# Will this change to a Trainium2 kernel pass its check?

The kernel runs 3 model parts in a row (pythia1b, helium, granmoe) on the 8 cores of one Trainium2 chip. It is written with Tile and Bass and kept as a source tree under src/, which a build step joins into one file. The check builds it, runs it in the instruction-level simulator with the race detector on, and compares the outputs with a reference. The source before the change passes.

## The change

~~~diff
--- a/src/granmoe/finish.py
+++ b/src/granmoe/finish.py
@@ -23,5 +23,7 @@
     k.hold(k.pe, arrival(k, "z"))
     out = k.a.f32(bank, P, 256)
     k.hold(k.dve, add_parts(k, out, k.a["recv_z"]))
-    k.done("dve", k.dve.scalar_tensor_tensor(k.a["g_out"], out, RESIDUAL, k.a["g_rows"], ALU.mult, ALU.add))
+    k.hold(k.dve, k.residual_kept)
+    k.decoded = k.done("dve", k.dve.scalar_tensor_tensor(k.a["g_out"], out, RESIDUAL, k.a["g_rows"], ALU.mult, ALU.add))
+    k.release(bank, k.decoded)
 
--- a/src/schedule.py
+++ b/src/schedule.py
@@ -32,12 +32,12 @@
         section.finish("rows_h1", *k.pieces_h[1])
         section.finish("recv_z", k.part_z)
         section.finish("g_rows", k.residual_kept)
+        section.finish("g_out", k.decoded)
     stored(k, "rows_b", store.prompt_b)
     stored(k, "rows_a", store.prompt_a)
     stored(k, "rows_h0", store.helium_0)
     stored(k, "rows_h1", store.helium_1)
     with k.open("final"):
-        g_finish.rows(k, 0)
         exchange.all_sent(k)
     store.decoded(k)
 def finish_first(k, section):
@@ -142,7 +142,8 @@
     g_finish.residual(k, 7)
     take(rows)
     to_root(k, 1)
-    g_body.warm(k, 4)
+    g_body.warm(k, 3)
+    g_finish.rows(k, 0)
 def to_root(k, n):
     piece = row_transfer(k.a[f"rows_h{n}"][:, :OWN], k.a[f"rows_h{n}"])
     exchange.to_root(k, [exchange.Job(f"rows_h{n}", [piece], k.pieces_h[n], from_root=False)])
~~~

## Review

The diff moves g_finish.rows from the section "final" in src/schedule.py to the end of an earlier function and adds a wait and a bank release, with the done mark that was already there now kept as k.decoded. Which sections, tiles and marks stand around both places in src/schedule.py?

~~~text
$ cat -n src/schedule.py | sed -n '1,80p'
1	from src.common import consts, exchange, store, vectors
2	from src.common.exchange import arrival, row_transfer, sent
3	from src.common.kit import take
4	from src.common.shapes import OWN
5	from src.granmoe import body as g_body
6	from src.granmoe import finish as g_finish
7	from src.granmoe import load as g_load
8	from src.granmoe import prepare
9	from src.granmoe import project
10	from src.helium import body as h_body
11	from src.helium import load as h_load
12	from src.helium import norm as h_norm
13	from src.pythia1b import finish, load, norm, prompt, second
14	def run(k):
15	    with k.open("constants", ends=("pool",)) as section:
16	        consts.emit(k)
17	        section.finish("ones", k.ones_made)
18	        norm.constants(k)
19	        prepare.constants(k)
20	    with k.open("first") as section:
21	        layer_one(k)
22	        finish_first(k, section)
23	    with k.open("middle") as section:
24	        forget_first(k)
25	        layer_two(k)
26	        finish_middle(k, section)
27	    with k.open("second") as section:
28	        forget_middle(k)
29	        layer_three(k, *end_of_layer_two(k))
30	        section.finish("rows_a", k.pieces_a[-1])
31	        section.finish("rows_h0", *k.pieces_h[0])
32	        section.finish("rows_h1", *k.pieces_h[1])
33	        section.finish("recv_z", k.part_z)
34	        section.finish("g_rows", k.residual_kept)
35	    stored(k, "rows_b", store.prompt_b)
36	    stored(k, "rows_a", store.prompt_a)
37	    stored(k, "rows_h0", store.helium_0)
38	    stored(k, "rows_h1", store.helium_1)
39	    with k.open("final"):
40	        g_finish.rows(k, 0)
41	        exchange.all_sent(k)
42	    store.decoded(k)
43	def finish_first(k, section):
44	    section.finish("recv_y", k.scaled)
45	    section.finish_loads("w_gate")
46	    finish_banks(k, section, *range(8))
47	    section.finish("h_sq0", k.square_sums)
48	    section.finish("x w_v w_q w_k h_a h_m w_up", k.up_done)
49	    section.finish("w_o w_down hid_a hid_b mix_t", k.down_done)
50	    section.finish("send_p", k.parts_kept)
51	    section.finish("recv_p fold_tmp own_b", k.folded_b)
52	    section.finish("x_own x_a x_b", k.residual_turned)
53	    section.finish("piece rows_b", k.pieces_b[-1])
54	    section.finish("k_past", k.keys_read)
55	    section.finish("keys_t", k.keys_repeated)
56	    section.finish("f_q f_k f_v", k.weights_folded)
57	    section.finish("y_last", k.kept)
58	    section.finish("g_x g_mix", k.cleared)
59	    section.finish("rows_2", k.small["biases"].now())
60	    section.finish_others(k.up_done)
61	    section.finish_loads("h_up_lo h_up_hi h_down g_wo")
62	def finish_middle(k, section):
63	    section.finish("h_hid h_root h_tmp0 h_tmp1", k.joined[-1])
64	    section.finish("h_down recv_x", k.now("pe"))
65	    finish_banks(k, section, 2, 3, 4, 0)
66	    section.finish("w_gate h_up_lo h_up_hi recv_y", k.gate_up_done)
67	    section.finish("h_sq0", k.root_summed)
68	    section.finish("send_x", k.shared)
69	    section.finish("send_h", k.now("dve"), k.now("act"))
70	    section.finish("recv_z", k.parts_cleared)
71	    section.finish_others(k.gate_up_done)
72	def finish_banks(k, section, *numbers):
73	    for n in numbers:
74	        section.finish(f"bank{n}", *k.banks[n].free)
75	def forget_first(k):
76	    k.residual_turned = k.square_sums = k.cleared = k.keys_repeated = None
77	def forget_middle(k):
78	    k.joined, k.parts_cleared = [None] * len(k.joined), None
79	def stored(k, rows, out, *after):
80	    with k.open(rows) as section:
~~~

Lines 27-42 of src/schedule.py show section "second" finishing rows_a to g_rows, then four stored sections, then "final". Open candidates: g_out's place, residual_kept and the recv_z arrival. What runs before the new g_finish.rows in the rest of the file?

~~~text
$ cat -n src/schedule.py | sed -n '79,158p'
79	def stored(k, rows, out, *after):
80	    with k.open(rows) as section:
81	        store.rows_landed(k, section, rows, *after)
82	    out(k)
83	def layer_one(k):
84	    for sp_half, act_half in zip(load.prompt(k, 0), load.prompt(k, 1)):
85	        k.stream.load(k.sp, *sp_half)
86	        k.stream.load(k.act, *act_half)
87	    vectors.load_gains(k)
88	    vectors.load_small(k)
89	    k.stream.feed(load.projections(k) + load.up(k) + load.out(k))
90	    vectors.load_own(k)
91	    k.stream.feed(g_load.projections(k) + g_load.keys(k))
92	    prompt.projections(k, prompt.front(k))
93	    k.stream.feed(h_load.gate(k), k.k_filled)
94	    prompt.attention_and_up(k)
95	    k.hold(k.pool, k.softmax_done)
96	    project.clear(k)
97	    second.up_first_half(k, range(2))
98	    second.prepare_on_dve(k)
99	    take(second.down(k, "b", range(16)))
100	    second.send_parts(k, "b")
101	    second.turn_keys(k)
102	    second.up_first_half(k, range(2, 8))
103	    second.gather_half_b(k)
104	    up = h_load.up_low(k)
105	    k.stream.feed(up[:3], sent(k, "part_b"))
106	    k.stream.feed(up[3:], arrival(k, "y"), sent(k, "y"))
107	    k.stream.feed(h_load.up_high(k) + h_load.down(k) + g_load.output(k), k.up_done)
108	    prepare.repeat_keys(k)
109	    project.keep_residual(k)
110	    half_a = second.down(k, "a", range(16))
111	    take(half_a, 6)
112	    k.pieces_b = second.turn_rows(k, "b", k.folded_b)
113	    second.send_rows(k, "b", *k.pieces_b, arrival(k, "y"))
114	    prepare.load_library(k)
115	    for n in range(2):
116	        take(half_a, 2)
117	        h_norm.squares(k, n)
118	    take(half_a)
119	    second.send_parts(k, "a", arrival(k, "y"))
120	    h_norm.scale_input(k)
121	    h_norm.add_squares(k)
122	def layer_two(k):
123	    h_body.gate_and_up(k)
124	    exchange.signal(k, "gated", "recv_h0 recv_h1 rows_h0 rows_h1", k.gate_up_done)
125	    h_body.decoded_parts(k)
126	    exchange.gather(k, "x", k.a["send_x"], k.a["recv_x"], k.shared, arrival(k, "read"))
127	def end_of_layer_two(k):
128	    k.stream.feed(g_load.values(k))
129	    folded_a, sort = finish.fold(k, "a"), prepare.sort_values(k)
130	    take(sort, 3)
131	    take(h_body.down_lane(k, 0))
132	    h_body.send_lane(k, 0)
133	    lane_1 = h_body.down_lane(k, 1)
134	    take(lane_1, 2)
135	    second.rows_a(k, folded_a)
136	    return lane_1, sort
137	def layer_three(k, lane_1, sort):
138	    rows = g_body.decode(k, lane_1, sort)
139	    exchange.to_root(k, [g_finish.parts(k)])
140	    take(rows, 1)
141	    to_root(k, 0)
142	    g_finish.residual(k, 7)
143	    take(rows)
144	    to_root(k, 1)
145	    g_body.warm(k, 4)
146	def to_root(k, n):
147	    piece = row_transfer(k.a[f"rows_h{n}"][:, :OWN], k.a[f"rows_h{n}"])
148	    exchange.to_root(k, [exchange.Job(f"rows_h{n}", [piece], k.pieces_h[n], from_root=False)])
~~~

What does src/granmoe/finish.py do in rows, residual and the sends of part z?

~~~text
$ cat -n src/granmoe/finish.py | sed -n '1,60p'
1	from src.common.exchange import Job, arrival
2	from src.common.fold import add_parts
3	from src.common.kit import ALU
4	from src.common.shapes import P
5	from src.granmoe.config import PADDED, RESIDUAL, SEQS
6	def residual(k, bank):
7	    k.bank(bank)
8	    out = k.a.bf16(bank, P, 2, 128)
9	    for i in range(4):
10	        for j in range(2):
11	            last = k.pe.transpose(out[PADDED * i : PADDED * (i + 1), j, :], k.a["g_x"][:, 2 * i + j, :], k.a["ident"])
12	    k.hold(k.dve, k.done("pe", last))
13	    k.residual_kept = k.done("dve", k.dve.tensor_copy(k.a["g_rows"].rearrange("p (q j) -> p j q", j=2), out))
14	    k.release(bank, k.residual_kept)
15	def parts(k):
16	    transfers = []
17	    for first in (0, 2 * PADDED):
18	        rows = slice(first, first + PADDED + SEQS)
19	        transfers.append((lambda rank, rows=rows: k.a["recv_z"][rows, rank, :], k.a["recv_z"][rows, 0, :]))
20	    return Job("z", transfers, (k.part_z,), from_root=False)
21	def rows(k, bank):
22	    k.bank(bank)
23	    k.hold(k.pe, arrival(k, "z"))
24	    out = k.a.f32(bank, P, 256)
25	    k.hold(k.dve, add_parts(k, out, k.a["recv_z"]))
26	    k.done("dve", k.dve.scalar_tensor_tensor(k.a["g_out"], out, RESIDUAL, k.a["g_rows"], ALU.mult, ALU.add))
~~~

Line 22 of src/granmoe/finish.py opens the bank, line 23 makes pe wait for arrival z, and line 26 writes g_out from g_rows on dve. Hazards: g_out bytes shared with live tiles, g_rows or recv_z lost, pe or dve queue blocked. Where are g_out, g_rows and recv_z named in src/?

~~~text
$ grep -rnE 'g_out|g_rows|recv_z|part_z|decoded|residual_kept' src
src/schedule.py:33:        section.finish("recv_z", k.part_z)
src/schedule.py:34:        section.finish("g_rows", k.residual_kept)
src/schedule.py:42:    store.decoded(k)
src/schedule.py:70:    section.finish("recv_z", k.parts_cleared)
src/schedule.py:125:    h_body.decoded_parts(k)
src/common/store.py:18:def decoded(k):
src/common/store.py:20:        (k.act, k.sp)[i // 2].dma_start(out=k.outs[2][:, 256 * i : 256 * i + 256], in_=k.a["g_out"][PADDED * i : PADDED * i + SEQS, :])
src/granmoe/body.py:25:    k.part_z = attend.output(k, 6, mixed)
src/granmoe/plan.py:18:    ("recv_z", "w3", 32768, (P, 8, 256), BF16, "gate_up", "final"),
src/granmoe/plan.py:35:    ("g_rows", "w1", SMALL + 3584, (P, 256), F32, "hdown", "final"),
src/granmoe/plan.py:36:    ("g_out", "w1", SMALL + 4608, (P, 256), BF16, "hdown", "final"),
src/granmoe/finish.py:13:    k.residual_kept = k.done("dve", k.dve.tensor_copy(k.a["g_rows"].rearrange("p (q j) -> p j q", j=2), out))
src/granmoe/finish.py:14:    k.release(bank, k.residual_kept)
src/granmoe/finish.py:19:        transfers.append((lambda rank, rows=rows: k.a["recv_z"][rows, rank, :], k.a["recv_z"][rows, 0, :]))
src/granmoe/finish.py:20:    return Job("z", transfers, (k.part_z,), from_root=False)
src/granmoe/finish.py:25:    k.hold(k.dve, add_parts(k, out, k.a["recv_z"]))
src/granmoe/finish.py:26:    k.done("dve", k.dve.scalar_tensor_tensor(k.a["g_out"], out, RESIDUAL, k.a["g_rows"], ALU.mult, ALU.add))
src/granmoe/prepare.py:39:    k.parts_cleared = k.settle("pool", k.pool.memset(k.a["recv_z"], 0.0))
src/granmoe/attend.py:77:    kept = k.done("act", k.act.copy(k.a["recv_z"][:, 0, :], out))
src/helium/body.py:23:def decoded_parts(k):
~~~

src/granmoe/plan.py line 36 declares g_out in w1 with marks hdown to final, and line 18 recv_z in w3. Which tiles are declared near them?

~~~text
$ cat -n src/granmoe/plan.py | sed -n '1,37p'
1	from src.common.arena import BF16, F32
2	from src.common.shapes import P
3	from src.granmoe.config import COLUMNS, HEAD, LANES, NEW, PADDED, PAIRS, ROWS, SEQS, TILES
4	SMALL = 8192
5	BUFFERS = [
6	    ("k_past", "act", 36864, (ROWS, SEQS, LANES * HEAD), BF16, "front", "up"),
7	    ("v_stage", "w3", 8192, (ROWS, SEQS, LANES * HEAD), BF16, "gate_up", "decode"),
8	    ("v_past", "w3", 20480, (ROWS, LANES, SEQS * HEAD), BF16, "hdown", "decode"),
9	    ("g_wq", "act", 49152, (P, TILES, 2 * HEAD), BF16, "front", "down_b"),
10	    ("g_wk", "act", 51200, (P, TILES, HEAD), BF16, "front", "down_b"),
11	    ("g_wv", "act", 52224, (P, TILES, HEAD), BF16, "front", "down_b"),
12	    ("f_tmp", "act", 53248, (P, 2, TILES * HEAD), F32, "front", "down_b"),
13	    ("g_wo", "w2", 28672, (P, 2, 1024), BF16, "down_a", "final"),
14	    ("keys_t", "act", 49152, (P, PAIRS, COLUMNS), BF16, "up", "decode"),
15	    ("f_q", "act", 57984, (P, TILES, 2, 2 * HEAD), BF16, "front", "decode"),
16	    ("f_k", "act", 62080, (P, TILES, 2 * HEAD), BF16, "front", "decode"),
17	    ("f_v", "act", 64128, (P, TILES, 2 * HEAD), BF16, "front", "decode"),
18	    ("recv_z", "w3", 32768, (P, 8, 256), BF16, "gate_up", "final"),
19	    ("g_trig", "const", 3264, (P, 2, 32), BF16, "front", "final"),
20	    ("row_trig", "const", 1472, (1, 2, 32), BF16, "front", "front"),
21	    ("parity", "const", 2816, (P, PAIRS, 2, 2), F32, "front", "final"),
22	    ("pick_new", "const", 3008, (NEW + 1, P), BF16, "front", "final"),
23	    ("g_x", "const", 3392, (P, TILES, PADDED), BF16, "up", "decode"),
24	    ("g_sq", "w1", SMALL + 512, (P, TILES, SEQS), BF16, "hdown", "decode"),
25	    ("g_root", "w1", SMALL + 896, (P, SEQS), F32, "hdown", "decode"),
26	    ("g_mask", "w1", SMALL + 992, (P, PAIRS, 2, 2), F32, "hdown", "decode"),
27	    ("g_q", "w1", SMALL + 1184, (P, PAIRS, 2, 2), BF16, "hdown", "decode"),
28	    ("g_ktmp", "w1", SMALL + 1280, (P, PAIRS, 2), F32, "hdown", "decode"),
29	    ("g_v", "w1", SMALL + 1376, (P, SEQS), F32, "hdown", "decode"),
30	    ("g_top", "w1", SMALL + 1472, (P, 2, 48), F32, "hdown", "decode"),
31	    ("g_diff", "w1", SMALL + 1856, (P, LANES, 48), F32, "hdown", "decode"),
32	    ("g_p", "w1", SMALL + 2624, (P, LANES, 48), BF16, "hdown", "decode"),
33	    ("g_tmp", "w1", SMALL + 3008, (P, 3, 48), F32, "hdown", "decode"),
34	    ("g_mix", "const", 3904, (P, 16, 2, 2), BF16, "up", "decode"),
35	    ("g_rows", "w1", SMALL + 3584, (P, 256), F32, "hdown", "final"),
36	    ("g_out", "w1", SMALL + 4608, (P, 256), BF16, "hdown", "final"),
37	]
~~~

The arrival hold on pe is not yet resolved. Which semaphores and counts do arrival, sent, to_root and all_sent of src/common/exchange.py use?

~~~text
$ cat -n src/common/exchange.py | sed -n '1,69p'
1	from typing import NamedTuple
2	from concourse.libnrt import PhysicalAddress
3	from concourse.replica_groups import get_dma_mask_from_physical, logical_to_physical_core_id
4	from src.common.order import Mark
5	from src.common.shapes import CORES, OWN
6	NODE_CORES, ALL_ENGINES = 128, 16
7	class Port:
8	    def __init__(self, k, name):
9	        self.arrived, self.sent = (k.tc.alloc_semaphore(f"{kind}_{name}") for kind in ("arrived", "sent"))
10	        self.total, self.own = 0, k.pool.remote_dma_broadcast_local_sem_inc
11	def _open(k, name, after):
12	    port = k.ports[name] = Port(k, name)
13	    k.hold(k.pool, *after)
14	    return port
15	def _send(k, name, out, in_, after, **pattern):
16	    port = _open(k, name, after)
17	    inst = k.pool.remote_dma_broadcast_einops(out, in_, port.arrived, port.sent, **pattern)
18	    port.total = inst.ins.remote_sem_inc()
19	class Job(NamedTuple):
20	    name: str
21	    transfers: list
22	    after: tuple
23	    from_root: bool = True
24	def to_root(k, jobs):
25	    ports = [Port(k, job.name) for job in jobs]
26	    for port, job in zip(ports, jobs):
27	        senders = range(0 if job.from_root else 1, CORES)
28	        port.total, port.own = sum(_engines(r) for r in senders) * len(job.transfers), ALL_ENGINES * len(job.transfers)
29	        k.ports[job.name] = port
30	    for arm in k.pool.switch_core_id(n=NODE_CORES):
31	        rank = arm.logical % CORES
32	        root = PhysicalAddress.from_phys(logical_to_physical_core_id(arm.logical - rank))
33	        mask = get_dma_mask_from_physical(arm.pa.phys, root.phys)
34	        assert mask.bit_count() == _engines(rank)
35	        for port, job in zip(ports, jobs):
36	            for mark in job.after:
37	                k.pool.wait_ge(mark.sem, mark.value)
38	            sent = 0
39	            if rank or job.from_root:
40	                for to, source in job.transfers:
41	                    k.pool.remote_dma(to(rank), source, port.arrived, port.sent, root.pnc, root.rid, mask)
42	                    sent += _engines(rank)
43	            if rank:
44	                k.pool.sem_inc(port.arrived, port.total)
45	            if sent < port.own:
46	                k.pool.sem_inc(port.sent, port.own - sent)
47	def all_sent(k):
48	    for name in k.ports:
49	        k.hold(k.pool, sent(k, name))
50	def _engines(rank):
51	    return ALL_ENGINES if rank < CORES // 2 else 8
52	def arrival(k, name):
53	    return Mark(k.ports[name].arrived, k.ports[name].total, None)
54	def sent(k, name):
55	    return Mark(k.ports[name].sent, k.ports[name].own, None)
56	def signal(k, name, buffers, *after):
57	    port = _open(k, name, after)
58	    inst = k.pool.remote_sem_update_broadcast(port.arrived, port.sent, release=[k.a[buffer] for buffer in buffers.split()])
59	    port.total = inst.ins.remote_sem_inc()
60	def scatter(k, name, send, recv, *after):
61	    _send(k, name, recv, send, after, rearrange="R p S t -> S p R t")
62	def lane_of(ap, lane):
63	    return ap.rearrange("p (i j) t -> p j i t", j=2)[:, lane]
64	def both_lanes(ap):
65	    return ap.rearrange("p (i j) t -> p i (j t)", j=2)
66	def gather(k, name, mine, every, *after):
67	    _send(k, name, every, mine, after, repeat="R p f -> S p R f")
68	def row_transfer(piece, rows):
69	    return lambda rank: rows[:, rank * OWN : (rank + 1) * OWN], piece
~~~

Line 145 of src/schedule.py warms after to_root, and decode is called at line 138. In which order does src/granmoe/body.py use the banks?

~~~text
$ cat -n src/granmoe/body.py | sed -n '1,31p'
1	from src.common.kit import take
2	from src.common.warm import warm_wide
3	from src.granmoe import attend, project
4	from src.helium import body as h_body
5	from src.helium import finish as h_finish
6	def decode(k, lane_1, sort):
7	    k.act.preload_act_table_set("natural_log_exp_and_others")
8	    lane_0 = h_finish.fold(k)
9	    squared = project.inputs(k, 6)
10	    take(lane_1, 2)
11	    project.root(k, 5, squared)
12	    project.keep(k, 7, project.products(k, 7))
13	    take(sort)
14	    take(lane_1, 2)
15	    found = attend.top(k, 6, attend.scores(k, 6))
16	    take(lane_1)
17	    h_body.send_lane(k, 1)
18	    powers = attend.powers(k, 6, found)
19	    warm(k, 2)
20	    take(lane_0, 2)
21	    attend.sums(k, (5, 7), powers)
22	    mixed = attend.mix(k, 1)
23	    take(lane_0)
24	    warm(k, 1)
25	    k.part_z = attend.output(k, 6, mixed)
26	    warm(k, 4)
27	    rows = h_finish.rows(k, (2, 3), 5)
28	    take(rows, 1)
29	    return rows
30	def warm(k, count):
31	    warm_wide(k, count, 0, k.a["g_wo"][:, 0, :512])
~~~

Line 25 of src/granmoe/finish.py calls add_parts. Which engine and which tiles does src/common/fold.py use for it?

~~~text
$ cat -n src/common/fold.py | sed -n '1,34p'
1	from src.common.kit import ALU
2	from src.common.shapes import CORES, P
3	def add_parts(k, out, recv):
4	    for r in range(CORES):
5	        last = k.pe.matmul(out, k.a["ident"], recv[:, r, :], start=r == 0, stop=r == CORES - 1)
6	    return k.done("pe", last)
7	def sum_parts(k, recv):
8	    width = recv.shape[-1]
9	    tmp = k.a["fold_tmp"][:, :, :width]
10	    pairs = recv.rearrange("p (q r) t -> p q r t", r=2)
11	    k.hold(k.dve, k.now("dve"))
12	    yield k.settle("dve", k.dve.tensor_tensor(tmp, pairs[:, 0], pairs[:, 1], ALU.add))
13	    for q in range(2, CORES // 2):
14	        yield k.settle("dve", k.dve.tensor_tensor(tmp, tmp, pairs[:, q], ALU.add))
15	    yield k.settle("dve", k.dve.tensor_tensor(tmp[:, 0, :], tmp[:, 0, :], tmp[:, 1, :], ALU.add))
16	def to_rows(k, own, pieces, bank, engines, *ready):
17	    n, one = pieces[0][0].stop - pieces[0][0].start, len(set(engines)) == 1
18	    banks = [bank if one else bank + m for m in range(len(pieces))]
19	    for b in set(banks):
20	        k.bank(b)
21	    k.hold(k.pe, *ready)
22	    outs = [k.a.bf16(bank, n, len(pieces), 2, P)[:, m] if one else k.a.bf16(banks[m], n, 2, P) for m in range(len(pieces))]
23	    turned, marks = [], []
24	    for (tokens, _), out in zip(pieces, outs):
25	        for j in range(2):
26	            last = k.pe.transpose(out[:, j, :], own[:, j, tokens], k.a["ident"])
27	        turned.append(k.done("pe", last))
28	    for m, (_, piece) in enumerate(pieces):
29	        on, copy = (k.dve, k.dve.tensor_copy) if engines[m] == "dve" else (k.act, k.act.copy)
30	        k.hold(on, turned[-1 if one else m])
31	        marks.append(k.done(engines[m], copy(piece.rearrange("p (q j) -> p j q", j=2), outs[m])))
32	    for b in set(banks):
33	        k.release(b, marks[-1] if one else marks[banks.index(b)])
34	    return marks
~~~

Hazards: (a) pe reads slot 0 of recv_z on the root, where lines 39 and 43 of src/common/exchange.py skip the root and arrival z need not cover the root's act copy; (b) bytes of g_out; (c) pe queue. What surrounds line 77 of src/granmoe/attend.py?

~~~text
$ cat -n src/granmoe/attend.py | sed -n '22,79p'
22	    over_lanes = k.dve.tensor_reduce(top[:, 0, :], out.rearrange("p l n -> p n l"), axis=mybir.AxisListType.X, op=ALU.max)
23	    k.hold(k.pool, k.done("dve", over_lanes))
24	    return k.done("pool", k.pool.partition_all_reduce(top[:, 1, :], top[:, 0, :], P, bass_isa.ReduceOp.max))
25	def powers(k, bank, found):
26	    out, diff = k.a.f32(bank, P, LANES, 48), k.a["g_diff"]
27	    k.hold(k.dve, found)
28	    every = k.a["g_top"][:, 1, :].unsqueeze(1).broadcast_to([P, LANES, 48])
29	    subtracted = k.done("dve", k.dve.tensor_tensor(diff, out, every, ALU.subtract))
30	    k.release(bank, subtracted)
31	    k.hold(k.act, subtracted)
32	    return k.done("act", k.act.activation(k.a["g_p"], diff, ACT.Exp, scale=SCORE_SCALE))
33	def sums(k, banks, powers):
34	    for bank in banks:
35	        k.bank(bank)
36	    k.hold(k.pe, powers)
37	    p, total, new = k.a["g_p"], k.a.f32(banks[0], P, 48), k.a.f32(banks[1], P, 48)
38	    for lane in range(LANES):
39	        rows = rows_of(lane)
40	        last = k.pe.matmul(total, k.a["ones"][:rows, :], p[:rows, lane, :], start=lane == 0, stop=lane == LANES - 1)
41	    summed = k.done("pe", last)
42	    weighed = k.done("pe", k.pe.matmul(new, k.a["pick_new"], p[: NEW + 1, LANES - 1, :], start=True, stop=True))
43	    tmp = k.a["g_tmp"]
44	    k.hold(k.dve, summed)
45	    k.settle("dve", k.dve.reciprocal(tmp[:, 0, :], total))
46	    k.dve.tensor_tensor(tmp[:, 0, :], tmp[:, 0, :], k.a["parity"].rearrange("p r a g -> p (r a g)"), ALU.mult)
47	    k.hold(k.dve, weighed)
48	    v = k.a["g_v"].unsqueeze(2).broadcast_to([P, SEQS, 2])
49	    both = k.dve.tensor_tensor(tmp[:, 1, :].rearrange("p (t g) -> p t g", g=2), new.rearrange("p (t g) -> p t g", g=2), v, ALU.mult)
50	    ready = k.done("dve", both)
51	    for bank in banks:
52	        k.release(bank, ready)
53	def mix(k, bank):
54	    k.bank(bank)
55	    k.hold(k.pe, *k.values_made)
56	    out, p = k.a.f32(bank, P, 48), k.a["g_p"]
57	    for pair in range(PAIRS):
58	        for lane in range(LANES):
59	            v, weights = k.a["v_past"][:, lane, P * pair : P * (pair + 1)], p[:ROWS, lane, 4 * pair : 4 * pair + 4]
60	            last = k.pe.matmul(out[:, 4 * pair : 4 * pair + 4], v, weights, start=lane == 0, stop=lane == LANES - 1)
61	    tmp = k.a["g_tmp"]
62	    k.hold(k.dve, k.done("pe", last), k.now("dve"))
63	    added = k.settle("dve", k.dve.tensor_tensor(tmp[:, 2, :], tmp[:, 1, :], out, ALU.add))
64	    k.release(bank, added)
65	    mixed = k.a["g_mix"][:, :PAIRS].rearrange("p r a g -> p (r a g)")
66	    return k.done("dve", k.dve.tensor_tensor(mixed, tmp[:, 2, :], tmp[:, 0, :], ALU.mult))
67	def output(k, bank, mixed):
68	    k.bank(bank)
69	    k.hold(k.pe, mixed)
70	    out = k.a.f32(bank, P, 256)
71	    for i in range(4):
72	        for g in range(2):
73	            weights = k.a["g_mix"][:, :, :, g].rearrange("p r a -> p (r a)")
74	            rows, w = out[PADDED * i : PADDED * (i + 1), :], k.a["g_wo"][:, g, 256 * i : 256 * i + 256]
75	            last = k.pe.matmul(rows, weights, w, start=g == 0, stop=g == 1)
76	    k.hold(k.act, k.done("pe", last))
77	    kept = k.done("act", k.act.copy(k.a["recv_z"][:, 0, :], out))
78	    k.release(bank, kept)
79	    return kept
~~~

Hazard (a) needs the pe waits that follow the copy into recv_z. Which marks does pe wait for in src/helium/finish.py, and on which engine are they set?

~~~text
$ cat -n src/helium/finish.py | sed -n '1,39p'
1	from src.common.exchange import arrival
2	from src.common.fold import sum_parts
3	from src.common.kit import ALU
4	from src.common.shapes import CORES, HALF, OWN, P
5	ROWS = 96
6	def _piece(k, n, lane):
7	    return k.a[f"rows_h{n}"][:, :OWN].rearrange("p (q j) -> p j q", j=2)[:, lane, :]
8	def fold(k):
9	    k.hold(k.dve, arrival(k, "part_h0"))
10	    yield from sum_parts(k, k.a["recv_h0"])
11	    own = k.dve.tensor_tensor(k.a["own_h"], k.a["fold_tmp"][:, 0, :HALF], k.a["own_b"][:, 0, :], ALU.add)
12	    k.folded_h = k.done("dve", own)
13	def rows(k, banks, bank):
14	    k.pieces_h = [(), ()]
15	    _sum_and_turn(k, 0, banks[0])
16	    yield
17	    k.bank(bank)
18	    k.hold(k.pe, k.folded_h)
19	    out = k.a.bf16(bank, ROWS, 2, P)
20	    for n in range(2):
21	        last = k.pe.transpose(out[:, n, :], k.a["own_h"][:, ROWS * n : ROWS * (n + 1)], k.a["ident"])
22	    k.hold(k.act, k.done("pe", last))
23	    for n in range(2):
24	        k.pieces_h[n] += (k.done("act", k.act.copy(_piece(k, n, 0), out[:, n, :])),)
25	    k.release(bank, k.pieces_h[1][0])
26	    yield
27	    _sum_and_turn(k, 1, banks[1])
28	    yield
29	def _sum_and_turn(k, n, bank):
30	    k.bank(bank)
31	    k.hold(k.pe, arrival(k, "part_h1"))
32	    out, tokens = k.a.f32(bank, ROWS, P), slice(ROWS * n, ROWS * (n + 1))
33	    k.pe.matmul(out, k.a["own_b"][:, 1, tokens], k.a["ident"], start=True, stop=False, skip_group_check=True)
34	    for r in range(CORES):
35	        last = k.pe.matmul(out, k.a["recv_h1"][:, r, tokens], k.a["ident"], start=False, stop=r == CORES - 1, skip_group_check=True)
36	    k.hold(k.act, k.done("pe", last))
37	    kept = k.done("act", k.act.copy(_piece(k, n, 1), out))
38	    k.pieces_h[n] += (kept,)
39	    k.release(bank, kept)
~~~

Hazard (b) asks who shares bytes with g_out at w1 offset 12800, which is 8192 plus 4608, for 512 bytes. Which plan lines of src/ place a buffer in w1?

~~~text
$ grep -rnE '\("[a-z_0-9]+", "w1"' src
src/pythia1b/plan.py:4:    ("x", "w1", 0, (P, 3, 2048), BF16, "front", "front"),
src/pythia1b/plan.py:5:    ("w_v", "w1", 12288, (P, 2, 2048), BF16, "front", "qk"),
src/pythia1b/plan.py:6:    ("w_q", "w1", 20480, (P, 2, 2048), BF16, "front", "qk"),
src/pythia1b/plan.py:7:    ("w_k", "w1", 28672, (P, 2, 2048), BF16, "front", "qk"),
src/pythia1b/plan.py:8:    ("h_a", "w1", 36864, (P, TILES, T), BF16, "front", "qk"),
src/pythia1b/plan.py:9:    ("h_m", "w1", 49280, (P, TILES, T), BF16, "front", "up"),
src/granmoe/plan.py:24:    ("g_sq", "w1", SMALL + 512, (P, TILES, SEQS), BF16, "hdown", "decode"),
src/granmoe/plan.py:25:    ("g_root", "w1", SMALL + 896, (P, SEQS), F32, "hdown", "decode"),
src/granmoe/plan.py:26:    ("g_mask", "w1", SMALL + 992, (P, PAIRS, 2, 2), F32, "hdown", "decode"),
src/granmoe/plan.py:27:    ("g_q", "w1", SMALL + 1184, (P, PAIRS, 2, 2), BF16, "hdown", "decode"),
src/granmoe/plan.py:28:    ("g_ktmp", "w1", SMALL + 1280, (P, PAIRS, 2), F32, "hdown", "decode"),
src/granmoe/plan.py:29:    ("g_v", "w1", SMALL + 1376, (P, SEQS), F32, "hdown", "decode"),
src/granmoe/plan.py:30:    ("g_top", "w1", SMALL + 1472, (P, 2, 48), F32, "hdown", "decode"),
src/granmoe/plan.py:31:    ("g_diff", "w1", SMALL + 1856, (P, LANES, 48), F32, "hdown", "decode"),
src/granmoe/plan.py:32:    ("g_p", "w1", SMALL + 2624, (P, LANES, 48), BF16, "hdown", "decode"),
src/granmoe/plan.py:33:    ("g_tmp", "w1", SMALL + 3008, (P, 3, 48), F32, "hdown", "decode"),
src/granmoe/plan.py:35:    ("g_rows", "w1", SMALL + 3584, (P, 256), F32, "hdown", "final"),
src/granmoe/plan.py:36:    ("g_out", "w1", SMALL + 4608, (P, 256), BF16, "hdown", "final"),
src/helium/plan.py:5:    ("w_gate", "w1", 0, (P, 8, 2 * HIDDEN), BF16, "attend", "gate_up"),
src/helium/plan.py:6:    ("h_up_lo", "w1", 28160, (P, 6, 2 * HIDDEN), BF16, "attend", "gate_up"),
src/helium/plan.py:7:    ("h_up_hi", "w1", 49280, (P, 2, 2 * HIDDEN), BF16, "down_a", "gate_up"),
src/helium/plan.py:22:    ("rows_h0", "w1", 0, (96, 2048), BF16, "hdown", "final"),
src/helium/plan.py:23:    ("rows_h1", "w1", 4096, (96, 2048), BF16, "hdown", "final"),
~~~

Hazard (a) so far: the pe waits of rows in src/helium/finish.py lines 13-39 are bank marks, arrival part_h1 and folded_h, none of them the copy of line 77. Which banks does down_lane use in src/helium/body.py?

~~~text
$ cat -n src/helium/body.py | sed -n '1,38p'
1	from src.common import exchange
2	from src.common.exchange import arrival, sent
3	from src.granmoe import prepare
4	from src.helium import down, gate_up, norm
5	from src.helium.config import HID_TILES
6	ROOT_BANK = 1
7	DOWN_BANKS = (2, 3, 4, 0)
8	def gate_and_up(k):
9	    k.joined, k.gated = [None] * HID_TILES, [None] * HID_TILES
10	    k.act.preload_act_table_set("natural_log_exp_and_others")
11	    prepare.clear_parts(k)
12	    for f in range(HID_TILES):
13	        gate_up.product(k, f, 0)
14	        if f == 1:
15	            norm.root(k, ROOT_BANK)
16	            k.act.preload_act_table_set("silu_and_others")
17	            exchange.signal(k, "read", "recv_x", k.root_summed)
18	    for f in range(HID_TILES):
19	        filled = gate_up.product(k, f, 1)
20	        gate_up.scale(k, f, filled)
21	        gate_up.join(k, f)
22	    k.gate_up_done = k.now("pe")
23	def decoded_parts(k):
24	    k.hold(k.act, sent(k, "part_a"))
25	    k.hold(k.dve, sent(k, "part_a"))
26	    down.last_tokens(k, ROOT_BANK, range(6))
27	    down.product(k, 0, DOWN_BANKS[-1], range(6))
28	    filled = down.last_tokens(k, ROOT_BANK, range(6, 7))
29	    down.keep_last(k, ROOT_BANK, filled)
30	    down.keep_part(k, 0, DOWN_BANKS[-1], down.product(k, 0, DOWN_BANKS[-1], range(6, 7)))
31	def down_lane(k, lane):
32	    for n, d in enumerate(range(2 - lane, 16, 2)):
33	        bank = DOWN_BANKS[(n + 7 * lane) % 4]
34	        down.keep_part(k, d, bank, down.product(k, d, bank, range(HID_TILES)))
35	        yield
36	def send_lane(k, lane):
37	    send = exchange.lane_of(k.a["send_h"], lane)
38	    exchange.scatter(k, f"part_h{lane}", send, k.a[f"recv_h{lane}"], k.now("act"), arrival(k, "gated"))
~~~

src/helium/body.py frees banks 2, 3, 4 and 0 before part_z. Hazard (a) is therefore unclosed on the root. Does the check report the read of recv_z slot 0?

## Verdict

1. The change moves g_finish.rows from section final into section second, after warm(3). recv_z stays finished at part_z, g_rows at residual_kept.
2. Before, add_parts read recv_z in a later section, so Tile made pe wait for part_z, the act copy into slot 0 (attend.py 77).
3. Now pe waits for arrival z (granmoe/finish.py 23). On cores other than the root, the pool waits for part_z and then increments arrived itself (exchange.py 36-44), so the copy is ordered. On the root, rank 0, the condition of line 43 fails, so line 44 is skipped, and from_root is False: arrived z comes from ranks 1-7, which says nothing of the root's own act copy.
4. Later pe waits do not replace it: banks 2, 3 and 0 were freed by down_lane (body.py 14 and 16), bank 5 and 7 by sums on dve (attend.py 50-52), folded_h by line 23, all traced before part_z; arrival part_h1 comes from a send at body.py 17. Bank 6, freed by part_z, is not reopened. Slot 0 on the root is unordered: this weighs most and fires.
5. Closed: g_out, w1 12800-13312, meets w_gate, finished in middle, and ends clear of g_rows (11776-12800) and rows_h1 (4096-8192). The g_rows read waits for residual_kept. The pool sends z before pe waits, so no cycle.
6. Open but light: final now holds pool waits alone.

Forecast: data race.

## The check

~~~text
tile_stack_pythia1b_helium_granmoe.py: 42 modules, 1706 lines
E   concourse.bass_interp.WorkerRaceCondition: Worker process crashed during simulation: 1 (exit code 1)
E   Worker 1 raised bass_rust.RaceCondition: Single-core race (core 0)
E   READ(timed_kernel/recv_z_2869) without proper synchronization with prior op WRITE(timed_kernel/recv_z_2869) which is Activation instruction #143, but this READ is only synchronized with Activation instructions through #142.
E   Prior Instruction I-4647 : ACT TensorCopy wait:S[count_pool]>=15 out=[dt.bfloat16@timed_kernel/recv_z_2869_set:[[2048, 128], [1, 256]]] in=[dt.float32@bank6_set:[[512, 128], [1, 256]]]  update:S[count_act]++1 layer=timed_kernel
E   Current Instruction I-6750 :  PE Matmult wait:S[count_pool]>=15 out=[dt.float32@bank0_set:[[512, 128], [1, 256]]] in=[dt.bfloat16@timed_kernel/recv_z_2869_set:[[2048, 128], [1, 256]], dt.bfloat16@timed_kernel/ident_99_set:[[128, 128], [1, 128]]] start_tensor_calc=True stop_tensor_calc=False tile_size=(128, 128) tile_position=(0, 0)  layer=timed_kernel
E   Prior WRITE AP: PhysicalAccessPattern(ap=[[2048, 128], [1, 256]], offset=0, dtype=dt.bfloat16, dynamic_ap_info=None, memref='timed_kernel/recv_z_2869', memsetref='timed_kernel/recv_z_2869_set', shape_register=None, bass_ap=None)
E   Current READ AP: PhysicalAccessPattern(ap=[[2048, 128], [1, 256]], offset=0, dtype=dt.bfloat16, dynamic_ap_info=None, memref='timed_kernel/recv_z_2869', memsetref='timed_kernel/recv_z_2869_set', shape_register=None, bass_ap=None)
E   Shadow view of prior WRITE:2160
E   Shadow view of current READ:2160
E   Prior Instruction Traceback:
E     File "test_sim_stack_pythia1b_helium_granmoe.py", line 1161, in test_tile_stack_pythia1b_helium_granmoe
E       _rtest()
E     File "test_sim_stack_pythia1b_helium_granmoe.py", line 867, in test_tile_stack_pythia1b_helium_granmoe
E       _ret = tile_stack_pythia1b_helium_granmoe_kernel(tc, ins, outs)
E     File "src/main.py:23, in tile_stack_pythia1b_helium_granmoe_kernel
E       schedule__run(k)
E     File "src/schedule.py:29, in schedule__run
E       schedule__layer_three(k, *schedule__end_of_layer_two(k))
E     File "src/schedule.py:138, in schedule__layer_three
E       rows = granmoe_body__decode(k, lane_1, sort)
E     File "src/granmoe/body.py:25, in granmoe_body__decode
E       k.part_z = granmoe_attend__output(k, 6, mixed)
E     File "src/granmoe/attend.py:77, in granmoe_attend__output
E       kept = k.done("act", k.act.copy(k.a["recv_z"][:, 0, :], out))
E   Current Instruction Traceback:
E     File "test_sim_stack_pythia1b_helium_granmoe.py", line 1161, in test_tile_stack_pythia1b_helium_granmoe
E       _rtest()
E     File "test_sim_stack_pythia1b_helium_granmoe.py", line 867, in test_tile_stack_pythia1b_helium_granmoe
E       _ret = tile_stack_pythia1b_helium_granmoe_kernel(tc, ins, outs)
E     File "src/main.py:23, in tile_stack_pythia1b_helium_granmoe_kernel
E       schedule__run(k)
E     File "src/schedule.py:29, in schedule__run
E       schedule__layer_three(k, *schedule__end_of_layer_two(k))
E     File "src/schedule.py:146, in schedule__layer_three
E       granmoe_finish__rows(k, 0)
E     File "src/granmoe/finish.py:25, in granmoe_finish__rows
E       k.hold(k.dve, common_fold__add_parts(k, out, k.a["recv_z"]))
E     File "src/common/fold.py:5, in common_fold__add_parts
E       last = k.pe.matmul(out, k.a["ident"], recv[:, r, :], start=r == 0, stop=r == common_shapes__CORES - 1)
E   caused by RuntimeError: in instruction I-6750: OpDebugInfo(OpDebugInfoData { op_name: None, tensorizer_id: None, filename: Some("tile_stack_pythia1b_helium_granmoe.py"), lineno: Some(896), bass_funcname: Some("common_fold__add_parts"), kernel_name: Some("test_tile_stack_pythia1b_helium_granmoe:timed_kernel"), 
1 failed
~~~

## Finding the cause

The output answers yes: core 0 reports pe's read of recv_z slot 0 against the act copy of src/granmoe/attend.py line 77, one act instruction past what pe had seen. Does a pe wait for part_z beside arrival z cure it, and does the check then pass?

The race detector stops on core 0: the pe Matmult of add_parts (src/common/fold.py line 5) reads recv_z, whose prior write is act instruction 143, the copy of src/granmoe/attend.py line 77, while pe is synchronized with act through 142 alone. The call moved into section second, src/schedule.py line 146, set it off. In section final, Tile ordered pe after part_z; inside a body it adds no such wait. Line 23 of src/granmoe/finish.py waits for arrival z. Ranks 1 to 7 raise their own arrived semaphore after waiting for part_z (src/common/exchange.py lines 36 to 44), but rank 0 does not, and its arrivals come from the other ranks. Slot 0 of the root, its own part, is thus read without a wait for that copy.

~~~diff
--- a/src/granmoe/finish.py
+++ b/src/granmoe/finish.py
@@ -20,7 +20,7 @@
     return Job("z", transfers, (k.part_z,), from_root=False)
 def rows(k, bank):
     k.bank(bank)
-    k.hold(k.pe, arrival(k, "z"))
+    k.hold(k.pe, arrival(k, "z"), k.part_z)
     out = k.a.f32(bank, P, 256)
     k.hold(k.dve, add_parts(k, out, k.a["recv_z"]))
     k.hold(k.dve, k.residual_kept)
~~~

The check likely passes. pe waits for the act mark part_z in the same section, so the copy into slot 0 comes before the matmuls on the root as well, and the call of g_finish.rows stays in section second.

~~~text
tile_stack_pythia1b_helium_granmoe.py: 42 modules, 1706 lines
Relative error of output 0 in the simulator: 4.123e-03
Relative error of output 1 in the simulator: 4.884e-03
Relative error of output 2 in the simulator: 4.925e-03
1 passed
~~~

## Why

The change moves g_finish.rows from section final into section second. There the pe matmuls of add_parts (src/common/fold.py) read slot 0 of recv_z, written by the act copy in src/granmoe/attend.py line 77. Their wait for arrival z does not cover this copy on rank 0: in src/common/exchange.py lines 43-44 only the other ranks raise their own arrived semaphore, after waiting for part_z. The changed kernel ended in a RaceCondition on core 0 naming that copy and that matmul; with k.part_z added to pe's wait in src/granmoe/finish.py, the check passed. In these runs, the root's read of recv_z failed in the copy's own section with arrival z alone, and held there with the wait for part_z added; before the change it held in a later section.

Read before the verdict: src/schedule.py:1-80, src/schedule.py:79-158, src/granmoe/finish.py:1-60, src/granmoe/plan.py:1-37, src/common/exchange.py:1-69, src/granmoe/body.py:1-31, src/common/fold.py:1-34, src/granmoe/attend.py:22-79, src/helium/finish.py:1-39, src/helium/body.py:1-38.
